# Will this change to a Trainium2 kernel pass its check?

The kernel runs 3 model parts in a row (eva02, sana, gemma270) on the 8 cores of one Trainium2 chip. It is written with Tile and Bass and kept as a source tree under src/, which a build step joins into one file. The check builds it, runs it in the instruction-level simulator with the race detector on, and compares the outputs with a reference. The source before the change passes.

## The change

~~~diff
--- a/src/common/arena.py
+++ b/src/common/arena.py
@@ -7,7 +7,7 @@
     "const": 10624,
     "ring": SLOT_BYTES * SLOTS,
     "early": 34816,
-    "mail": 15616,
+    "mail": 15680,
 }
 REGIONS["work"] = END - BASE - sum(REGIONS.values())
 def region_start(name):
--- a/src/common/exchange.py
+++ b/src/common/exchange.py
@@ -1,5 +1,5 @@
 from concourse.replica_groups import get_cc_xor_peer_info, get_hbm_peer
-from src.common.arena import WIDTH
+from src.common.arena import FP32, WIDTH
 ARMS, CORES = 128, 8
 ENGINES = 8
 def route_to_first(logical):
@@ -32,6 +32,9 @@
         m.nc.gpsimd.remote_dma_broadcast_einops(out, in_, remote_sem=there, local_sem=here, **pattern)
         self.sent[name] = (here, m.nc.gpsimd.remote_dma_broadcast_local_sem_inc, None)
         return (there, 16, None)
+    def hello(self):
+        out = self.box("hello", [128, 8, 2], FP32)
+        return self.spread("hello", out, self.m.const["zero"][:, 0:2], [self.m.const["ones_at"]], repeat="R p c -> S p R c")
     def to_peer(self, name, out, in_, after):
         m, g = self.m, self.m.nc.gpsimd
         there, here = self.semaphores(name)
--- a/src/eva02/attend.py
+++ b/src/eva02/attend.py
@@ -1,4 +1,5 @@
 from concourse import mybir
+from src.common import warm
 from src.eva02 import peaks
 OP = mybir.AluOpType
 ACT = mybir.ActivationFunctionType
@@ -58,10 +59,12 @@
 def run(m, L, cols, after_rows):
     for tile in range(8):
         peaks.find(m, L, 0, tile, 2 * (tile % 3))
+        warm.keep(m, 7, 1)
         if tile == 4:
             peaks.to_row(m, L, 0, 0, 6)
-    peaks.find(m, L, 1, 0, 4, False)
+    peaks.score(m, L, 1, 0, 4)
     peaks.to_row(m, L, 0, 1, 7)
+    peaks.reduce(m, L, 1, 0, 4, False)
     after_rows()
     scores(m, L, 0)
     scores(m, L, 1)
--- a/src/eva02/layer.py
+++ b/src/eva02/layer.py
@@ -15,7 +15,7 @@
         m.dve.mark(m.nc.vector.memset(L.zhT[0 : C.OLD, g, C.HID_KT - 1, :], 0.0))
 def begin(m, L):
     L.rstd_at, L.z_at, L.turned, L.hT_at = {}, {}, {}, {0: [], 1: []}
-    L.raw_at, L.products_at, L.turn_free, L.turns, L.arm_at, L.row_at, L.peak_at, L.mix_at = {}, {}, [None, None], 0, {}, {}, {}, {}
+    L.scored, L.raw_at, L.products_at, L.turn_free, L.turns, L.arm_at, L.row_at, L.peak_at, L.mix_at = {}, {}, {}, [None, None], 0, {}, {}, {}, {}
     L.p_at, L.p_free = [None] * 3, [None] * 3
 def projections(m, L, cols):
     act, dve = m.act, m.dve
--- a/src/eva02/peaks.py
+++ b/src/eva02/peaks.py
@@ -1,20 +1,24 @@
 from concourse import mybir
 OP = mybir.AluOpType
 ROW = (64, 0)
-def find(m, L, h, tile, pair, whole=True):
-    q, k, v = L.arm["q"], L.arm["k"], m.nc.vector
-    done = []
+def score(m, L, h, tile, pair):
+    q, k = L.arm["q"], L.arm["k"]
     for half in range(2):
         m.pe.wait(L.arm_at["q", tile // 4], L.arm_at["k", half])
         m.bank_wait(pair + half)
         rhs = k[:, h, half * 512 : half * 512 + 512]
-        done.append(m.pe.mark(m.nc.tensor.matmul(m.psum.bank(pair + half), q[:, h, tile * 128 : (tile + 1) * 128], rhs, start=True, stop=True)))
+        inst = m.nc.tensor.matmul(m.psum.bank(pair + half), q[:, h, tile * 128 : (tile + 1) * 128], rhs, start=True, stop=True)
+        L.scored[h, tile, half] = m.pe.mark(inst)
+def reduce(m, L, h, tile, pair, whole):
     for half in range(1 if whole else 2):
-        m.dve.wait(done[1] if whole else done[half])
+        m.dve.wait(L.scored[h, tile, 1 if whole else half])
         src = m.psum.banks(pair, 2).rearrange("p a b -> p (a b)") if whole else m.psum.bank(pair + half)
-        mark = m.dve.mark(v.tensor_reduce(L.peak[:, h, tile, half : half + 1], src, mybir.AxisListType.X, OP.max))
+        mark = m.dve.mark(m.nc.vector.tensor_reduce(L.peak[:, h, tile, half : half + 1], src, mybir.AxisListType.X, OP.max))
         m.bank_free(mark, *((pair, pair + 1) if whole else (pair + half,)))
     L.peak_at[h, tile] = mark
+def find(m, L, h, tile, pair, whole=True):
+    score(m, L, h, tile, pair)
+    reduce(m, L, h, tile, pair, whole)
 def to_row(m, L, h, half, bank):
     tiles = range(half * 4, half * 4 + 4)
     four = slice(half * 4, half * 4 + 4)
--- a/src/eva02/project.py
+++ b/src/eva02/project.py
@@ -26,7 +26,7 @@
         L.mo.piece(half, L.x1[:, cols], done)
         warm.keep(m, 7, 4, marks[half], done)
     L.mo.close(C.EPS)
-    warm.keep(m, 7, 4, L.mo.joined)
+    warm.keep(m, 7, 2, L.mo.joined)
 def turn_own(m, L, cols):
     m.act.wait(cols.ready)
     m.dve.wait(cols.ready)
--- a/src/sana/layer.py
+++ b/src/sana/layer.py
@@ -3,16 +3,18 @@
 def run(m, L, cols, rows, meanwhile):
     L.m1.close(C.EPS)
     warm.keep(m, 7, 4)
-    warm.keep(m, 7, 4, L.m1.joined)
+    warm.keep(m, 7, 2, L.m1.joined)
     norm_in.turned(m, L, cols)
     m.dve.mark(m.nc.vector.memset(L.part, 0.0))
     qkv.keys(m, L, rows)
     qkv.values(m, L, rows)
     qkv.state(m, L)
     got = mix.trade(m, L)
-    qkv.queries(m, L, cols)
+    qkv.queries(m, L, cols, meanwhile)
     mix.total(m, L, got)
-    meanwhile()
+    meanwhile(3)
+    warm.keep(m, 7, 4)
+    warm.keep(m, 7, 8, got)
     mix.shares(m, L)
     ffn.clear_old(m, L)
     project.project(m, L, rows)
--- a/src/sana/mix.py
+++ b/src/sana/mix.py
@@ -21,20 +21,17 @@
             rows, at = slice(32 * j, 32 * j + 32), slice(g * C.WITH_SUM, (g + 1) * C.WITH_SUM)
             inst[j] = t.matmul(m.psum.bank(j)[:, at], L.qT[rows, g, :], L.state[rows, at], start=True, stop=True)
     done = [m.pe.mark(i) for i in inst]
-    sums = [m.psum.bank(j, C.STATE).rearrange("p (g e) -> p g e", e=C.WITH_SUM) for j in range(4)]
-    for j in range(4):
-        m.dve.wait(done[j])
-        mark = m.dve.mark(v.tensor_scalar(L.den[:, j, :], sums[j][:, :, C.HEAD], C.MIX_EPS, None, OP.add))
-    m.dve.wait(mark)
+    sums = m.psum.banks(0, 4)[:, :, 0 : C.STATE].rearrange("p j (g e) -> p j g e", e=C.WITH_SUM)
+    m.dve.wait(*done)
+    m.dve.wait(m.dve.mark(v.tensor_scalar(L.den, sums[:, :, :, C.HEAD], C.MIX_EPS, None, OP.add)))
     m.dve.wait(m.dve.mark(v.reciprocal(L.den, L.den)))
-    out = L.mix.rearrange("p (g j e) -> p g j e", j=4, e=C.HEAD)
-    for j in range(4):
-        over = L.den[:, j, :].unsqueeze(2).to_broadcast([128, C.GROUPS, C.HEAD])
-        mark = m.dve.mark(v.tensor_tensor(out[:, :, j, :], sums[j][:, :, 0 : C.HEAD], over, OP.mult))
-        m.bank_free(mark, j)
+    out = L.mix.rearrange("p (g j e) -> p j g e", j=4, e=C.HEAD)
     L.mixT_at = []
-    for bank, lane, ks in ((4, m.act, range(0, 5)), (5, m.dve, range(5, 9))):
-        done = turn.blocks(m, bank, [L.mix[:, k * 128 : (k + 1) * 128] for k in ks], [mark])
-        src = m.psum.half_words(bank, len(ks) * 128).rearrange("p (k t) -> p k t", t=128)
-        L.mixT_at.append(turn.out_plain(m, lane, L.mixT[:, ks[0] : ks[-1] + 1, :], src, bank, done))
+    for bank, lane, a, b in ((4, m.act, 0, 4), (5, m.dve, 4, 9)):
+        over = L.den[:, :, a:b].unsqueeze(3).to_broadcast([128, 4, b - a, C.HEAD])
+        mark = m.dve.mark(v.tensor_tensor(out[:, :, a:b, :], sums[:, :, a:b, 0 : C.HEAD], over, OP.mult))
+        turned = turn.blocks(m, bank, [L.mix[:, k * 128 : (k + 1) * 128] for k in range(a, b)], [mark])
+        src = m.psum.half_words(bank, (b - a) * 128).rearrange("p (k t) -> p k t", t=128)
+        L.mixT_at += [turn.out_plain(m, lane, L.mixT[:, a:b, :], src, bank, turned)] * (b - a)
+    m.bank_free(mark, 0, 1, 2, 3)
 
--- a/src/sana/project.py
+++ b/src/sana/project.py
@@ -8,7 +8,7 @@
     for c in range(C.CHUNKS):
         w = m.stream.use(f"s_o{c}")
         a, b = c * C.CHUNK, (c + 1) * C.CHUNK
-        done = dense.group(m, c, C.CHUNK, lambda k: L.mixT[:, k, :], lambda k: w[:, k, :], range(C.KT), rows.row("sana_b_o", a, b), lambda k: L.mixT_at)
+        done = dense.group(m, c, C.CHUNK, lambda k: L.mixT[:, k, :], lambda k: w[:, k, :], range(C.KT), rows.row("sana_b_o", a, b), lambda k: L.mixT_at[k])
         m.stream.done(f"s_o{c}", done)
         m.dve.wait(done)
         for lo, hi in ((a, min(b, C.Y_WIDTH)), (C.Y_WIDTH, b)):
@@ -19,7 +19,7 @@
         L.m2.piece(c, L.x1[:, a:b], mark)
     warm.keep(m, 7, 4, mark)
     L.m2.close(C.EPS)
-    warm.keep(m, 7, 4, L.m2.joined)
+    warm.keep(m, 7, 2, L.m2.joined)
 def turned(m, L, cols):
     m.act.wait(cols.ready)
     m.dve.wait(cols.ready)
--- a/src/sana/qkv.py
+++ b/src/sana/qkv.py
@@ -34,7 +34,7 @@
     m.dve.wait(m.pe.mark(inst))
     L.part_at = m.dve.mark(m.nc.vector.tensor_copy(L.part[:, 0 : C.STATE], m.psum.bank(6, C.STATE)))
     m.bank_free(L.part_at, 6)
-def queries(m, L, cols):
+def queries(m, L, cols, between):
     L.qT_at = []
     for c in range(C.CHUNKS):
         w = m.stream.use(f"s_q{c}")
@@ -46,4 +46,5 @@
             mark = m.act.mark(m.nc.scalar.activation(L.qT[:, c * 3 + t, :], src, ACT.Relu, bias=cols.col("sana_b_q", c * 3 + t), scale=1.0))
         m.bank_free(mark, c)
         L.qT_at.append(mark)
+        between(c)
 
--- a/src/schedule.py
+++ b/src/schedule.py
@@ -40,6 +40,7 @@
         tokens.load_trig(m, E)
         tokens.load_all(m, E)
         consts.build(m)
+        hello = m.exchange.hello()
         for x in (cols, scols, gcols):
             x.clear()
         cols.load(m.act)
@@ -51,6 +52,7 @@
         attend.run(m, E, cols, rows.clear)
         m.preload("Silu")
         m.stream.issue(upto=m.stream.loads[14].name)
+        m.sp.wait(hello)
         load_cache(m, G, "k", E.early_free)
         tokens.load_own(m, E)
         rows.load(m.sp, ROWS)
@@ -65,10 +67,11 @@
         there = [m.exchange.to_first("y0", y0_all, E.y, E.y_at)]
     with m.section("sana"):
         m.preload("Gelu_apprx_tanh")
-        def while_state_travels():
-            gemma_tables.build(m, G, gcols)
-            for i in range(len(cache.GROUPS)):
-                cache.turn_keys(m, G, i, 3 + i % 4, (m.act, m.dve)[i % 2])
+        def while_state_travels(i):
+            if i == 3:
+                return gemma_tables.build(m, G, gcols)
+            for n in range(3 * i, 3 * i + 3):
+                cache.turn_keys(m, G, n, 4 + n % 3, m.dve)
         sana.run(m, S, scols, rows, while_state_travels)
         m.stream.issue()
         m.exchange.await_at_first(there[0], y0_all)
~~~

## Review

The change adds a hello broadcast, grows the mail region by 64 bytes, splits peaks.find and moves key turning between query chunks. Which files does src/ hold?

~~~text
$ wc -l src/*
    1 src/NAME
  206 src/build.py
   57 src/common/arena.py
   96 src/common/consts.py
   21 src/common/dense.py
   65 src/common/exchange.py
   77 src/common/machine.py
   26 src/common/norm.py
    5 src/common/order.py
   56 src/common/stream.py
   39 src/common/turn.py
    6 src/common/warm.py
   84 src/eva02/attend.py
   10 src/eva02/config.py
   67 src/eva02/ffn.py
   36 src/eva02/hidden.py
   67 src/eva02/layer.py
   33 src/eva02/norm_in.py
   32 src/eva02/peaks.py
   60 src/eva02/plan.py
   36 src/eva02/project.py
   34 src/eva02/qkv.py
   25 src/eva02/rope.py
   46 src/eva02/tokens.py
   87 src/gemma270/attend.py
   10 src/gemma270/cache.py
    8 src/gemma270/config.py
   73 src/gemma270/ffn.py
   14 src/gemma270/layer.py
   69 src/gemma270/plan.py
   27 src/gemma270/project.py
   54 src/gemma270/qkv.py
   23 src/gemma270/rms.py
   15 src/gemma270/tables.py
   13 src/main.py
   13 src/sana/config.py
   58 src/sana/ffn.py
   22 src/sana/layer.py
   39 src/sana/mix.py
   15 src/sana/norm_in.py
   48 src/sana/plan.py
   28 src/sana/project.py
   48 src/sana/qkv.py
   86 src/schedule.py
 1935 total
~~~

The listing names src/common/exchange.py with 65 lines, where hello is added. How do spread, box and the semaphores work there?

~~~text
$ cat -n src/common/exchange.py | sed -n '1,65p'
1	from concourse.replica_groups import get_cc_xor_peer_info, get_hbm_peer
2	from src.common.arena import WIDTH
3	ARMS, CORES = 128, 8
4	ENGINES = 8
5	def route_to_first(logical):
6	    peer = get_cc_xor_peer_info(logical, logical % CORES)
7	    mask, kept = peer.peer_dma_mask, 0
8	    for bit in range(16):
9	        if mask >> bit & 1 and kept.bit_count() < ENGINES:
10	            kept |= 1 << bit
11	    assert kept.bit_count() == ENGINES
12	    return peer.peer_pid, peer.peer_routing_id, kept
13	class Exchange:
14	    PAIR_ENGINES = 16
15	    def __init__(self, m):
16	        self.m = m
17	        self.at = 0
18	        self.sent = {}
19	    def box(self, name, shape, dtype):
20	        n = WIDTH[dtype]
21	        for d in shape[1:]:
22	            n *= d
23	        t = self.m.sbuf.place(name, shape, dtype, "mail", self.at)
24	        self.at += -(-n // 32) * 32
25	        return t
26	    def semaphores(self, name):
27	        return self.m.tc.alloc_semaphore(f"{name}_there"), self.m.tc.alloc_semaphore(f"{name}_here")
28	    def spread(self, name, out, in_, after, **pattern):
29	        m = self.m
30	        there, here = self.semaphores(name)
31	        m.pool.wait(*after)
32	        m.nc.gpsimd.remote_dma_broadcast_einops(out, in_, remote_sem=there, local_sem=here, **pattern)
33	        self.sent[name] = (here, m.nc.gpsimd.remote_dma_broadcast_local_sem_inc, None)
34	        return (there, 16, None)
35	    def to_peer(self, name, out, in_, after):
36	        m, g = self.m, self.m.nc.gpsimd
37	        there, here = self.semaphores(name)
38	        m.pool.wait(*after)
39	        for arm in g.switch_core_id(n=ARMS):
40	            peer = get_hbm_peer(arm.pa)
41	            assert peer.peer_dma_mask.bit_count() == self.PAIR_ENGINES
42	            g.remote_dma(out, in_, there, here, peer.peer_pid, peer.peer_routing_id, peer.peer_dma_mask)
43	        self.sent[name] = (here, self.PAIR_ENGINES, None)
44	        return (there, self.PAIR_ENGINES, None)
45	    def to_first(self, name, whole, in_, after):
46	        m, g = self.m, self.m.nc.gpsimd
47	        there, here = self.semaphores(name)
48	        m.pool.wait(*after)
49	        for arm in g.switch_core_id(n=ARMS):
50	            rank = arm.logical % CORES
51	            if rank:
52	                g.remote_dma(whole[rank * 128 : (rank + 1) * 128, :], in_, there, here, *route_to_first(arm.logical))
53	            else:
54	                g.sem_inc(here, ENGINES)
55	        self.sent[name] = (here, ENGINES, None)
56	        m.named.append(whole)
57	        return there
58	    def await_at_first(self, there, whole):
59	        m, s = self.m, self.m.nc.sync
60	        total = (CORES - 1) * ENGINES
61	        s.wait_ge(there, (s.partition_id() == 0) * total)
62	        s.clobber_nop([s.lower_ap(whole)])
63	        m.also[m.sp.mark(s.nop())] = [whole]
64	    def settle(self, *arrivals):
65	        self.m.pool.wait(*self.sent.values(), *arrivals)
~~~

The value 16 that spread returns is fixed, so the increments of a broadcast decide hello. Hazards so far: a semaphore of hello, its Pool wait, and its SP wait before load_cache in schedule.py. What does the mark of consts cover in consts.py, where const["zero"] and ones_at are set?

~~~text
$ cat -n src/common/consts.py | sed -n '1,80p'
1	import numpy as np
2	from concourse import mybir
3	from src.common.arena import BF16, FP32, Shelf
4	from src.common.machine import Batch
5	OP = mybir.AluOpType
6	def swap_matrix():
7	    p = np.zeros((128, 128), np.float32)
8	    for i in range(0, 128, 2):
9	        p[i + 1, i] = -1.0
10	        p[i, i + 1] = 1.0
11	    return p
12	def place(m, shelf):
13	    c = m.const
14	    c["raw"] = shelf.put("raw", [128, 256], FP32)
15	    c["eye32"] = c["raw"][:, 0:128]
16	    c["pair"] = shelf.put("pair", [128, 256], BF16)
17	    c["eye"], c["swap"] = c["pair"][:, 0:128], c["pair"][:, 128:256]
18	    for name, n, dtype in (("ones", 128, BF16), ("ones32", 128, FP32), ("zero", 8, FP32), ("minus_half", 16, FP32), ("spare", 8, FP32)):
19	        c[name] = shelf.put(name, [128, n], dtype)
20	    c["hot"] = shelf.put("hot", [128, 4, 128], BF16)
21	    c["spare_row"] = c["hot"].rearrange("p a b -> p (a b)")
22	def load(m, lane):
23	    table = m.nc.inline_tensor(np.concatenate([np.eye(128, dtype=np.float32), swap_matrix()], axis=1), name="eye_swap")
24	    m.preload("Exp")
25	    batch = Batch(m.tc, "eye_load")
26	    batch.add(lane, m.const["raw"], table[:, :])
27	    m.const["eye32_at"] = batch.all
28	def build(m):
29	    nc, c = m.nc, m.const
30	    for name, value in (("ones", 1.0), ("ones32", 1.0), ("zero", 0.0), ("minus_half", -0.5)):
31	        c["ones_at"] = m.pool.mark(nc.gpsimd.memset(c[name], value))
32	    m.pool.wait(c["ones_at"])
33	    m.pool.mark(nc.gpsimd.tensor_tensor(c["spare"][:, 0:1], c["ones32"][:, 0:1], c["minus_half"][:, 0:1], OP.pow))
34	    hot = c["hot"]
35	    m.dve.wait(m.dve.mark(nc.vector.memset(hot, 0.0)))
36	    for i in range(4):
37	        c["hot_at"] = m.dve.mark(nc.vector.memset(hot[32 * i : 32 * i + 1, i, :], 1.0))
38	    m.dve.wait(c["eye32_at"])
39	    c["eye_at"] = m.dve.mark(nc.vector.tensor_copy(c["pair"], c["raw"]))
40	class Rows:
41	    def __init__(self, m, shelf, width):
42	        self.m = m
43	        self.t = shelf.put("rows", [128, width], BF16)
44	        self.at = {}
45	    def clear(self):
46	        self.zeroed = self.m.pool.mark(self.m.nc.gpsimd.memset(self.t, 0.0))
47	    def load(self, lane, names):
48	        batch = Batch(self.m.tc, "rows")
49	        lane.wait(self.zeroed)
50	        for name, part, col in names:
51	            source = self.m.ins[name]
52	            n = source.shape[0]
53	            batch.add(lane, self.t[part : part + 1, col : col + n], source[:].unsqueeze(0))
54	            self.at[name] = (part, col)
55	        self.loaded = batch.all
56	    def row(self, name, a, b):
57	        part, col = self.at[name]
58	        self.m.pe.wait(self.loaded, self.m.const["hot_at"])
59	        return self.m.const["hot"][:, part // 32, :], self.t[:, col + a : col + b]
60	class Columns:
61	    def __init__(self, m, shelf, group, names):
62	        self.m, self.at, self.group = m, {}, group
63	        total = 0
64	        for name, n in names:
65	            self.at[name] = (total, n)
66	            total += n
67	        self.total = total
68	        self.raw = shelf.put(f"stage_{group}", [128, 128], BF16)
69	        self.t = shelf.put(f"cols_{group}", [128, total], FP32)
70	    def clear(self):
71	        self.zeroed = self.m.pool.mark(self.m.nc.gpsimd.memset(self.raw, 0.0))
72	    def load(self, lane):
73	        batch = Batch(self.m.tc, f"cols_{self.group}")
74	        lane.wait(self.zeroed)
75	        for name, (at, n) in self.at.items():
76	            source = self.m.ins[name]
77	            if len(source.shape) == 2:
78	                source = source[0, :]
79	            whole = source.shape[0] // 128
80	            batch.add(lane, self.raw[at : at + whole, :], source[0 : whole * 128].rearrange("(n p) -> n p", p=128))
~~~

In consts.py line 31 the four memsets run in one loop on Pool, and ones_at keeps the last mark; zero is memset before it, so the mark likely covers zero. Which tiles and banks does cache.turn_keys touch, and which waits does it hold?

~~~text
$ cat -n src/gemma270/cache.py | sed -n '1,10p'
1	from src.common import turn
2	from src.gemma270 import config as C
3	GROUPS = [(b, t, min(t + 4, C.TILES)) for b in range(C.SEQS) for t in range(0, C.TILES, 4)]
4	def turn_keys(m, L, group, bank, lane):
5	    b, t0, t1 = GROUPS[group]
6	    sources = [L.k[:, b, t, f, :] for t in range(t0, t1) for f in range(2)]
7	    done = turn.blocks(m, bank, sources, [L.kv_at["k", b]])
8	    src = m.psum.half_words(bank, len(sources) * 128)
9	    dst = L.k[:, b, t0:t1, :, :].rearrange("p t f e -> p (t f e)")
10	    L.keys_at = getattr(L, "keys_at", []) + [turn.out_plain(m, lane, dst, src, bank, done)]
~~~

In cache.py GROUPS takes steps of four tiles for each of C.SEQS, so its length depends on SEQS and TILES; the changed loop covers n from 0 to 8 when queries has three chunks. What are SEQS and TILES in the gemma270 config?

~~~text
$ cat -n src/gemma270/config.py | sed -n '1,8p'
1	D, HEADS, HEAD, FFN_OWN = 640, 4, 256, 256
2	PAST = 2176
3	SEQS, CORES = 2, 8
4	EPS = 1e-6
5	KT = D // 128
6	TILES = PAST // 128
7	SCORE_SCALE = 0.0625
8	TOKENS = SEQS * CORES
~~~

TILES is 2176 // 128, which is 17, so each sequence has the groups 0, 4, 8, 12 and 16, and two sequences make ten; the changed loop would leave group 9 unturned if queries has three chunks. How does gemma270/attend.py use keys_at and the last key tile of the second sequence?

~~~text
$ cat -n src/gemma270/attend.py | sed -n '1,80p'
1	from concourse import mybir
2	from src.gemma270 import config as C
3	OP = mybir.AluOpType
4	ACT = mybir.ActivationFunctionType
5	T = C.TILES
6	def scores(m, L):
7	    t, v = m.nc.tensor, m.nc.vector
8	    m.pe.wait(L.q_at, *L.keys_at)
9	    m.bank_wait(6)
10	    for b in range(C.SEQS):
11	        for tile in range(T):
12	            at = (b * T + tile) * 4
13	            for f in range(2):
14	                inst = t.matmul(m.psum.bank(6)[:, at : at + 4], L.k[:, b, tile, f, :], L.q16[:, b, f, :], start=f == 0, stop=f == 1)
15	    L.s_at = m.pe.mark(inst)
16	    m.dve.wait(L.q_at)
17	    for b in range(C.SEQS):
18	        k = L.k16[:, :, b : b + 1].to_broadcast([128, 2, 4])
19	        done = m.dve.mark(v.tensor_tensor(L.prod[:, b, :, :], L.q16[:, b, :, :], k, OP.mult))
20	    m.pe.wait(done, m.const["ones_at"])
21	    m.bank_wait(5)
22	    for f in range(2):
23	        inst = t.matmul(m.psum.bank(5, 8).rearrange("p (b h) -> p b h", h=4), m.const["ones32"], L.prod[:, :, f, :], start=f == 0, stop=f == 1)
24	    m.dve.wait(m.pe.mark(inst))
25	    L.new_at = m.dve.mark(v.tensor_copy(L.s[:, :, T, :], m.psum.bank(5, 8).rearrange("p (b h) -> p b h", h=4)))
26	    m.bank_free(L.new_at, 5)
27	def softmax(m, L):
28	    t, v, dve = m.nc.tensor, m.nc.vector, m.dve
29	    past = m.psum.bank(6, 2 * T * 4).rearrange("p (b t h) -> p b t h", t=T, h=4)
30	    dve.wait(L.s_at)
31	    peak = L.peak.rearrange("p (b h) -> p b h", h=4)
32	    done = dve.mark(v.tensor_reduce(peak, past.rearrange("p b t h -> p b h t"), mybir.AxisListType.X, OP.max))
33	    m.pe.wait(done)
34	    m.bank_wait(3)
35	    turned = m.psum.bank(3)[0:8, 0:128]
36	    dve.wait(m.pe.mark(t.transpose(turned, L.peak, m.const["eye32"])))
37	    done = dve.mark(v.tensor_reduce(L.top[0:8, 0:1], turned, mybir.AxisListType.X, OP.max))
38	    m.bank_free(done, 3)
39	    dve.wait(done)
40	    diag = L.diag[0:8, 5, 0:8]
41	    m.pe.wait(dve.mark(v.tensor_scalar(diag, m.const["eye32"][0:8, 0:8], L.top[0:8, 0:1], None, OP.mult)))
42	    m.bank_wait(7)
43	    dve.wait(m.pe.mark(t.matmul(m.psum.bank(7, 8), m.const["ones32"][0:8, :], diag, start=True, stop=True)), L.new_at)
44	    top = L.sums.rearrange("p (b h) -> p b h", h=4)
45	    done = dve.mark(v.tensor_tensor(top, m.psum.bank(7, 8).rearrange("p (b h) -> p b h", h=4), L.s[:, :, T, :], OP.max))
46	    m.bank_free(done, 7)
47	    dve.wait(done)
48	    for b in range(2):
49	        dve.mark(v.tensor_tensor(L.s[:, b, 0:T, :], past[:, b, :, :], top[:, b, :].unsqueeze(1).to_broadcast([128, T, 4]), OP.subtract))
50	    done = dve.mark(v.tensor_tensor(L.s[:, :, T, :], L.s[:, :, T, :], top, OP.subtract))
51	    m.bank_free(done, 6)
52	    m.act.wait(done)
53	    flat = "p b t h -> p (b t h)"
54	    L.p_at = m.act.mark(m.nc.scalar.activation(L.p.rearrange(flat), L.s.rearrange(flat), ACT.Exp, bias=m.const["zero"][:, 0:1], scale=C.SCORE_SCALE))
55	def values(m, L):
56	    t, v, dve = m.nc.tensor, m.nc.vector, m.dve
57	    m.pe.wait(L.p_at, L.kv_at["v", 0], L.kv_at["v", 1])
58	    m.bank_wait(0)
59	    sums = m.psum.bank(0, 8 * T).rearrange("p (b t h) -> p b t h", t=T, h=4)
60	    for b in range(2):
61	        inst = t.matmul(sums[:, b, :, :], m.const["ones"], L.p[:, b, 0:T, :], start=True, stop=True)
62	    summed = m.pe.mark(inst)
63	    m.bank_wait(1)
64	    for b in range(2):
65	        for f in range(2):
66	            at = (b * 2 + f) * 4
67	            for tile in range(T):
68	                inst = t.matmul(m.psum.bank(1)[:, at : at + 4], L.v[:, b, tile, f, :], L.p[:, b, tile, :], start=tile == 0, stop=tile == T - 1)
69	    mixed = m.pe.mark(inst)
70	    dve.wait(summed)
71	    total = L.top.rearrange("p (b h) -> p b h", h=4)
72	    done = dve.mark(v.tensor_reduce(total, sums.rearrange("p b t h -> p b h t"), mybir.AxisListType.X, OP.add))
73	    m.bank_free(done, 0)
74	    dve.wait(done, L.p_at)
75	    dve.wait(dve.mark(v.tensor_tensor(total, total, L.p[:, :, T, :], OP.add)))
76	    over = dve.mark(v.reciprocal(L.top, L.top))
77	    x = L.qkv[:, 10:12, :]
78	    for b in range(2):
79	        vnew = x[:, :, b : b + 1].to_broadcast([128, 2, 4])
80	        fresh = dve.mark(v.tensor_tensor(L.fresh[:, b, :, :], vnew, L.p[:, b, T, :].unsqueeze(1).to_broadcast([128, 2, 4]), OP.mult))
~~~

In gemma270/attend.py line 8 all marks in keys_at go to m.pe.wait without an index, and lines 10 to 14 multiply every tile of both sequences, including tile 16 of sequence 1, as if turned. What sets the count of chunks that queries in sana/qkv.py runs, and which banks do queries and state use?

~~~text
$ cat -n src/sana/qkv.py | sed -n '1,48p'
1	from concourse import mybir
2	from src.common import dense
3	from src.sana import config as C
4	ACT = mybir.ActivationFunctionType
5	OP = mybir.AluOpType
6	BANKS = {"k": 0, "v": 3}
7	def chunk(m, L, rows, n, c):
8	    w = m.stream.use(f"s_{n}{c}")
9	    bias = rows.row(f"sana_b_{n}", c * C.CHUNK, (c + 1) * C.CHUNK)
10	    done = dense.group(m, BANKS[n] + c, C.CHUNK, lambda k: L.hT[:, k, :], lambda k: w[:, k, :], range(C.KT), bias, lambda k: L.hT_at[k])
11	    m.stream.done(f"s_{n}{c}", done)
12	    return done
13	def keys(m, L, rows):
14	    for c in range(C.CHUNKS):
15	        m.act.wait(chunk(m, L, rows, "k", c))
16	        mark = m.act.mark(m.nc.scalar.activation(L.k[:, c * C.CHUNK : (c + 1) * C.CHUNK], m.psum.bank(c, C.CHUNK), ACT.Relu, bias=m.const["zero"][:, 0:1]))
17	        m.bank_free(mark, c)
18	    L.k_at = mark
19	def values(m, L, rows):
20	    m.dve.mark(m.nc.vector.memset(L.v[:, :, C.HEAD : C.WITH_SUM], 1.0))
21	    for c in range(C.CHUNKS):
22	        m.dve.wait(chunk(m, L, rows, "v", c))
23	        src = m.psum.bank(3 + c, C.CHUNK).rearrange("p (h e) -> p h e", e=C.HEAD)
24	        mark = m.dve.mark(m.nc.vector.tensor_copy(L.v[:, c * 12 : (c + 1) * 12, 0 : C.HEAD], src))
25	        m.bank_free(mark, 3 + c)
26	    L.v_at = mark
27	def state(m, L):
28	    m.pe.wait(L.k_at, L.v_at)
29	    m.bank_wait(6)
30	    for h in range(C.HEADS):
31	        g, j = divmod(h, 4)
32	        out = m.psum.bank(6)[32 * j : 32 * j + 32, g * C.WITH_SUM : (g + 1) * C.WITH_SUM]
33	        inst = m.nc.tensor.matmul(out, L.k[:, h * 32 : h * 32 + 32], L.v[:, h, :], start=True, stop=True)
34	    m.dve.wait(m.pe.mark(inst))
35	    L.part_at = m.dve.mark(m.nc.vector.tensor_copy(L.part[:, 0 : C.STATE], m.psum.bank(6, C.STATE)))
36	    m.bank_free(L.part_at, 6)
37	def queries(m, L, cols):
38	    L.qT_at = []
39	    for c in range(C.CHUNKS):
40	        w = m.stream.use(f"s_q{c}")
41	        done = dense.turned(m, c, lambda k, t: w[:, k, t * 128 : (t + 1) * 128], lambda k: L.hT[:, k, :], range(3), range(C.KT))
42	        m.stream.done(f"s_q{c}", done)
43	        m.act.wait(done, cols.ready)
44	        for t in range(3):
45	            src = m.psum.bank(c)[:, t * 128 : (t + 1) * 128]
46	            mark = m.act.mark(m.nc.scalar.activation(L.qT[:, c * 3 + t, :], src, ACT.Relu, bias=cols.col("sana_b_q", c * 3 + t), scale=1.0))
47	        m.bank_free(mark, c)
48	        L.qT_at.append(mark)
~~~

The count of chunks is set by the sana config, which the source of queries names as C.CHUNKS. What is CHUNKS there?

~~~text
$ cat -n src/sana/config.py | sed -n '1,13p'
1	D, HID, HEADS, HEAD = 1152, 2880 // 2, 36, 32
2	EPS, MIX_EPS = 1e-5, 1e-6
3	KT = D // 128
4	CHUNK = 384
5	CHUNKS = D // CHUNK
6	UP = [(a, min(a + CHUNK, HID)) for a in range(0, HID, CHUNK)]
7	HID_KT = -(-HID // 128)
8	OLD = 128 * HID_KT - HID
9	WITH_SUM = HEAD + 1
10	GROUPS = HEADS // 4
11	STATE = GROUPS * WITH_SUM
12	SHARE = -(-STATE // 8)
13	Y_WIDTH = 1024
~~~

CHUNKS is 1152 // 384, which is 3, so between runs with c of 0, 1 and 2, and those turn n from 0 to 8; layer.py then passes 3, which builds the tables. Does anything else in src/ turn keys or read the marks of groups or mixT?

~~~text
$ grep -rnE 'turn_keys|keys_at|GROUPS|while_state_travels|meanwhile|mixT_at|peaks\.|warm\.keep' src
src/sana/mix.py:19:    for g in range(C.GROUPS):
src/sana/mix.py:32:        over = L.den[:, j, :].unsqueeze(2).to_broadcast([128, C.GROUPS, C.HEAD])
src/sana/mix.py:35:    L.mixT_at = []
src/sana/mix.py:39:        L.mixT_at.append(turn.out_plain(m, lane, L.mixT[:, ks[0] : ks[-1] + 1, :], src, bank, done))
src/sana/config.py:10:GROUPS = HEADS // 4
src/sana/config.py:11:STATE = GROUPS * WITH_SUM
src/sana/layer.py:3:def run(m, L, cols, rows, meanwhile):
src/sana/layer.py:5:    warm.keep(m, 7, 4)
src/sana/layer.py:6:    warm.keep(m, 7, 4, L.m1.joined)
src/sana/layer.py:15:    meanwhile()
src/sana/project.py:11:        done = dense.group(m, c, C.CHUNK, lambda k: L.mixT[:, k, :], lambda k: w[:, k, :], range(C.KT), rows.row("sana_b_o", a, b), lambda k: L.mixT_at)
src/sana/project.py:20:    warm.keep(m, 7, 4, mark)
src/sana/project.py:22:    warm.keep(m, 7, 4, L.m2.joined)
src/sana/plan.py:17:        self.den = w.put("den", [128, 4, C.GROUPS], FP32)
src/schedule.py:68:        def while_state_travels():
src/schedule.py:70:            for i in range(len(cache.GROUPS)):
src/schedule.py:71:                cache.turn_keys(m, G, i, 3 + i % 4, (m.act, m.dve)[i % 2])
src/schedule.py:72:        sana.run(m, S, scols, rows, while_state_travels)
src/gemma270/cache.py:3:GROUPS = [(b, t, min(t + 4, C.TILES)) for b in range(C.SEQS) for t in range(0, C.TILES, 4)]
src/gemma270/cache.py:4:def turn_keys(m, L, group, bank, lane):
src/gemma270/cache.py:5:    b, t0, t1 = GROUPS[group]
src/gemma270/cache.py:10:    L.keys_at = getattr(L, "keys_at", []) + [turn.out_plain(m, lane, dst, src, bank, done)]
src/gemma270/attend.py:8:    m.pe.wait(L.q_at, *L.keys_at)
src/eva02/layer.py:59:    warm.keep(m, 3, 8, L.half_at[1])
src/eva02/project.py:7:    L.recv_at = m.exchange.spread("mix", L.recv, L.mixT, L.mixT_at, rearrange="R p (S t) -> S p R t")
src/eva02/project.py:27:        warm.keep(m, 7, 4, marks[half], done)
src/eva02/project.py:29:    warm.keep(m, 7, 4, L.mo.joined)
src/eva02/attend.py:43:    L.mixT_at = []
src/eva02/attend.py:56:        L.mixT_at.append(lane.mark(inst))
src/eva02/attend.py:57:        m.bank_free(L.mixT_at[-1], half)
src/eva02/attend.py:60:        peaks.find(m, L, 0, tile, 2 * (tile % 3))
src/eva02/attend.py:62:            peaks.to_row(m, L, 0, 0, 6)
src/eva02/attend.py:63:    peaks.find(m, L, 1, 0, 4, False)
src/eva02/attend.py:64:    peaks.to_row(m, L, 0, 1, 7)
src/eva02/attend.py:68:    peaks.find(m, L, 1, 1, 6, False)
src/eva02/attend.py:73:            peaks.find(m, L, 1, step + 2, 6, False)
src/eva02/attend.py:75:            peaks.to_row(m, L, 1, 0, 6)
src/eva02/attend.py:76:            peaks.to_row(m, L, 1, 1, 7)
~~~

turn_keys is called from schedule.py; apart from it, the order on the banks rests on the helper that transposes. Does turn.py take the bank wait and free, and does out_plain write in place only after the transpose has read?

~~~text
$ cat -n src/common/turn.py | sed -n '1,39p'
1	from concourse import mybir
2	OP = mybir.AluOpType
3	ACT = mybir.ActivationFunctionType
4	def blocks(m, bank, sources, after=()):
5	    m.pe.wait(m.const["eye_at"], *after)
6	    m.bank_wait(bank)
7	    out = m.psum.half_words(bank)
8	    for i, src in enumerate(sources):
9	        n = src.shape[1]
10	        inst = m.nc.tensor.transpose(out[0:n, i * 128 : i * 128 + src.shape[0]], src, m.const["eye"][0 : src.shape[0], 0 : src.shape[0]])
11	    return m.pe.mark(inst)
12	def out_scaled(m, lane, bank, pieces, after):
13	    lane.wait(after)
14	    marks = []
15	    for at, dst, scale, bias, *rows in pieces:
16	        src = m.psum.half_words(bank)[rows[0] if rows else slice(0, 128), at : at + dst.shape[1]]
17	        if lane is m.act:
18	            inst = m.nc.scalar.activation(dst, src, ACT.Identity, bias=bias, scale=scale)
19	        else:
20	            inst = m.nc.vector.tensor_scalar(dst, src, scale, bias, OP.mult, OP.add)
21	        marks.append(lane.mark(inst))
22	    m.bank_free(marks[-1], bank)
23	    return marks
24	def out_plain(m, lane, dst, src, bank, after):
25	    lane.wait(after)
26	    inst = m.nc.scalar.copy(dst, src) if lane is m.act else m.nc.vector.tensor_copy(dst, src)
27	    mark = lane.mark(inst)
28	    m.bank_free(mark, bank)
29	    return mark
30	def normalized(m, moments, x, z, out, pieces, scale, bias, again=()):
31	    marks = {}
32	    for ks, bank, lane in pieces:
33	        cols = slice(ks[0] * 128, ks[-1] * 128 + 128)
34	        done = moments.rows(z[:, cols], x[:, cols])
35	        turned = blocks(m, bank, [z[:, k * 128 : (k + 1) * 128] for k in ks], [done])
36	        places = [(i, k) for i, k in enumerate(ks)] + [(ks.index(b), k) for b, k in again if b in ks]
37	        got = out_scaled(m, lane, bank, [(i * 128, out[:, k, :], scale(k), bias(k)) for i, k in places], turned)
38	        marks |= {k: mark for (_, k), mark in zip(places, got)}
39	    return [marks[k] for k in sorted(marks)]
~~~

turn.py lines 6 and 28 take and free the bank of turn_keys, and keys_at is one list without indices; group 9 stays raw because n ends at 8. What does warm.keep do with bank 7, which the change puts inside the loop of attend.run and before mix.shares?

~~~text
$ cat -n src/common/warm.py | sed -n '1,6p'
1	def keep(m, bank, count, *after):
2	    m.pe.wait(*after)
3	    m.bank_wait(bank)
4	    for _ in range(count):
5	        inst = m.nc.tensor.matmul(m.psum.bank(bank), m.const["eye"], m.const["spare_row"], start=True, stop=True)
6	    m.bank_free(m.pe.mark(inst), bank)
~~~

warm.keep waits and frees bank 7. Open: the tolerance and the size rules and semaphore count of the broadcast. Does group 9, left raw, make the outputs differ?

## Verdict

1. The change splits the key turning over the query chunks, adds hello, and rearranges peaks and mix.
2. Before, schedule.py line 70 looped over len(cache.GROUPS). TILES is 2176 // 128 = 17, so range(0, 17, 4) gives five groups per sequence, ten for SEQS = 2.
3. Now CHUNKS is 1152 // 384 = 3; between gets 0, 1, 2, and turns n = 0 to 8. meanwhile(3) only builds the tables. Group 9, tile 16 of sequence 1, stays unturned.
4. gemma270/attend.py line 8 passes whatever keys_at holds to m.pe.wait, and lines 10 to 14 multiply all 17 tiles. The k load of sequence 1 is awaited by groups 5 to 8, so no race or unwritten read appears; 128 scores per head of sequence 1 come from raw keys.
5. Banks: turn.py lines 6 and 28 take and free 4 to 6; queries use 0 to 2. warm.keep waits and frees bank 7. In peaks, score keeps bank_wait, and reduce frees banks 4 and 5.
6. Mix: DVE waits for all four PE marks, each k keeps its copy mark, and the mark of the second DVE multiply frees banks 0 to 3.
7. hello follows ones_at, which follows the zero memset on Pool. Its 16 count and the size rules were not read: open, likely harmless.
8. The tolerance is unseen. Heaviest: group 9, likely wrong values.

Forecast: wrong values.

## The check

~~~text
tile_stack_eva02_sana_gemma270.py: 42 modules, 1785 lines
Relative error of output 0 in the simulator: 4.702e-03
Relative error of output 1 in the simulator: 4.268e-03
Relative error of output 2 in the simulator: 9.070e-02
E   AssertionError: relative error 9.070423e-02 > 2e-2 in output 2
E   assert 0.09070423009335896 < 0.02
1 failed
~~~

## Finding the cause

In the verdict run output 2 has relative error 9.070e-02 against 2e-2, while outputs 0 and 1 stay below 5e-3; that run alone does not isolate group 9. The bound is now known. Does turning the tenth group at the call with 3, after the tables, bring output 2 under it?

In src/schedule.py the old while_state_travels looped over all len(cache.GROUPS) groups. cache.py line 3 with TILES = 17 and SEQS = 2 makes ten. The changed function turns n from 3 * i to 3 * i + 2; queries calls it with i = 0, 1 and 2, as CHUNKS is 3, and sana/layer.py calls it with 3, where it returns after gemma_tables.build. Group 9, tile 16 of sequence 1, is thus loaded but never transposed. gemma270/attend.py lines 10 to 14 multiply that tile with q16 as if turned, so 128 keys get wrong scores. The line of the change that set it off is the return at i == 3.

~~~diff
--- a/src/schedule.py
+++ b/src/schedule.py
@@ -69,8 +69,8 @@
         m.preload("Gelu_apprx_tanh")
         def while_state_travels(i):
             if i == 3:
-                return gemma_tables.build(m, G, gcols)
-            for n in range(3 * i, 3 * i + 3):
+                gemma_tables.build(m, G, gcols)
+            for n in range(3 * i, min(3 * i + 3, len(cache.GROUPS))):
                 cache.turn_keys(m, G, n, 4 + n % 3, m.dve)
         sana.run(m, S, scols, rows, while_state_travels)
         m.stream.issue()
~~~

The check likely passes: the call with 3 builds the tables and turns group 9 in bank 4 on DVE, with the bank wait of turn.py. Output 2 likely falls well below 2e-2, and outputs 0 and 1 should stay at 4.702e-03 and 4.268e-03.

~~~text
tile_stack_eva02_sana_gemma270.py: 42 modules, 1785 lines
Relative error of output 0 in the simulator: 4.702e-03
Relative error of output 1 in the simulator: 4.268e-03
Relative error of output 2 in the simulator: 5.590e-03
1 passed
~~~

## Why

In src/schedule.py the changed while_state_travels turned key groups 0 to 8 in the calls with i = 0, 1 and 2, and at i = 3 returned after gemma_tables.build. GROUPS in src/gemma270/cache.py has ten entries, so group 9, tile 16 of sequence 1 in L.k, stayed untransposed. scores in src/gemma270/attend.py passes the marks that keys_at holds to m.pe.wait without an index and multiplies all 17 tiles of both sequences, so the missing mark stopped nothing. Output 2 had relative error 9.070e-02 against 2e-2; with group 9 turned at i = 3 and the rest of the change kept, it had 5.590e-03 and the check passed, which isolates the cause. In these runs output 2 failed with nine of ten groups turned, and the check passed where turn_keys covered every entry of GROUPS.

Read before the verdict: src/common/exchange.py:1-65, src/common/consts.py:1-80, src/gemma270/cache.py:1-10, src/gemma270/config.py:1-8, src/gemma270/attend.py:1-80, src/sana/qkv.py:1-48, src/sana/config.py:1-13, src/common/turn.py:1-39, src/common/warm.py:1-6.
